# Will this change to a Trainium2 kernel pass its check?

The kernel runs 3 model parts in a row (gemma270, modernb, openelm) on the 8 cores of one Trainium2 chip. It is written with Tile and Bass and kept as a source tree under src/, which a build step joins into one file. The check builds it, runs it in the instruction-level simulator with the race detector on, and compares the outputs with a reference. The source before the change passes.

## The change

~~~diff
--- a/src/ahead.py
+++ b/src/ahead.py
@@ -1,16 +1,11 @@
 from src.common import gains, matrices
-from src.common.order import Section
 from src.modernb import enter
 from src.modernb.config import HALO, OWN
 from src.openelm import cache
-def loads(k, *left):
-    queue = k.nc.gpsimd
-    with Section(k, "left") as s:
-        queue.clobber_nop([queue.lower_ap(t[:]) for t in left])
-        s.pool(queue.keepalive_nop([queue.lower_ap(k.c.ones[:])]))
-        s.ends(pool=[*left, k.c.ones])
+def loads(k):
+    queue = k.nc.sync
     matrices.load(k, queue)
-    enter.small(k, queue, queue.partition_id())
+    enter.small(k, queue, k.pid)
     cache.small(k, queue)
 def masks(k):
     matrices.build(k)
--- a/src/gemma/order.py
+++ b/src/gemma/order.py
@@ -11,13 +11,14 @@
     pid = nc.scalar.partition_id()
     load.small(k, nc.sync, pl.norm)
     load.small(k, nc.sync, pl.knorm, pl.qnorm)
-    load.key_places(k, nc.sync)
     nc.scalar.preload_act_table_set("natural_log_exp_and_others")
     for t in pl.tok.values():
         load.rows(k, t, nc.scalar, pid)
         load.turns(k, t, nc.scalar, pid)
-    load.row_places(k, nc.scalar, pid)
     k.stream.send(3)
+    k.pid = nc.sync.partition_id()
+    load.key_places(k, nc.sync)
+    load.row_places(k, nc.sync, k.pid)
 def enter(k):
     pl, bank = k.g, k.arena.bank
     consts.build(k)
@@ -53,8 +54,7 @@
         kv.turn(k, l, b)
     send(k, l, b)
     k.stream.send(after=[b.ks, b.vs])
-    if l == 0:
-        ahead.loads(k, b.ks, b.vs)
+    if l == 1:
         ahead.masks(k)
     with Flow(k, f"g{l}_attend"):
         query.project(k, l, b, w)
@@ -62,6 +62,8 @@
         gated(k, l, a, b, w)
     k.stream.free(w.k, w.v, w.q, w.o, *w.gate, *w.up)
     k.stream.send((2, None)[l])
+    if l == 0:
+        ahead.loads(k)
     with Flow(k, f"g{l}_down"):
         down(k, l, a, b, w)
     k.stream.free(w.down)
~~~

## Review

The change moves loads from the gpsimd queue to nc.sync, drops a Section called left, moves masks to layer 1, and in src/gemma/order.py adds k.pid from nc.sync.partition_id() and moves the place loads behind stream.send(3). What does the source of src/gemma/order.py hold around these lines?

~~~text
$ cat -n src/gemma/order.py | sed -n '1,80p'
1	from functools import partial
2	from src import ahead
3	from src.common import consts, gains
4	from src.common.flow import Flow
5	from src.common.pulse import beat
6	from src.gemma import attn, gate, kv, load, norm, proj, query
7	from src.gemma.config import A, B, DOWN, ENTER, GROUPS, OUT
8	from src.modernb import enter as hand
9	def start(k):
10	    nc, pl = k.nc, k.g
11	    pid = nc.scalar.partition_id()
12	    load.small(k, nc.sync, pl.norm)
13	    load.small(k, nc.sync, pl.knorm, pl.qnorm)
14	    load.key_places(k, nc.sync)
15	    nc.scalar.preload_act_table_set("natural_log_exp_and_others")
16	    for t in pl.tok.values():
17	        load.rows(k, t, nc.scalar, pid)
18	        load.turns(k, t, nc.scalar, pid)
19	    load.row_places(k, nc.scalar, pid)
20	    k.stream.send(3)
21	def enter(k):
22	    pl, bank = k.g, k.arena.bank
23	    consts.build(k)
24	    with Flow(k, "g_enter"):
25	        beat(k, 6, 5, 4)
26	        for i, g in enumerate((pl.norm, pl.knorm, pl.qnorm)):
27	            gains.turn(k, g, bank[(2, 5, 7)[i]])
28	        load.enter(k, pl.tok[A])
29	        beat(k, 6, 2, 4)
30	        norm.gained(k, pl.tok[A], pl.norm[0])
31	        norm.root(k, pl.tok[A], (ENTER[A][2], 0))
32	        norm.pre(k, pl.tok[A])
33	        beat(k, 6, 2, 4)
34	def layer(k, l):
35	    pl, w = k.g, k.gw[l]
36	    a, b = (pl.tok[g] for g in GROUPS)
37	    if l == 0:
38	        with Flow(k, "g0_keys"):
39	            kv.project(k, l, a, w)
40	            load.angles(k, a)
41	            load.enter(k, b)
42	            kv.turn(k, l, a)
43	        send(k, l, a)
44	        load.mask(k)
45	    with Flow(k, f"g{l}_ask"):
46	        norm.gained(k, b, pl.norm[l])
47	        norm.root(k, b, ((ENTER[B][2], 0), DOWN[B][2])[l])
48	        norm.pre(k, b)
49	        query.project(k, l, a, w)
50	        kv.project(k, l, b, w)
51	        if l == 0:
52	            load.angles(k, b)
53	        kv.turn(k, l, b)
54	    send(k, l, b)
55	    k.stream.send(after=[b.ks, b.vs])
56	    if l == 0:
57	        ahead.loads(k, b.ks, b.vs)
58	        ahead.masks(k)
59	    with Flow(k, f"g{l}_attend"):
60	        query.project(k, l, b, w)
61	        attend(k, l, a, b, w)
62	        gated(k, l, a, b, w)
63	    k.stream.free(w.k, w.v, w.q, w.o, *w.gate, *w.up)
64	    k.stream.send((2, None)[l])
65	    with Flow(k, f"g{l}_down"):
66	        down(k, l, a, b, w)
67	    k.stream.free(w.down)
68	    if l == 0:
69	        send(k, 1, a)
70	def gated(k, l, a, b, w):
71	    nc, pl = k.nc, k.g
72	    gate.multiply(k, a, w, 0, False)
73	    norm.root(k, b, OUT[B][1])
74	    norm.post(k, b, OUT[B][0][0], pl.norm[2 + l])
75	    norm.gained(k, b, pl.norm[4 + l])
76	    gate.multiply(k, a, w, 0, True)
77	    gate.multiply(k, a, w, 1, False)
78	    norm.root(k, b, OUT[B][2])
79	    norm.pre(k, b)
80	    gate.multiply(k, a, w, 1, True)
~~~

The old order runs ahead.loads and ahead.masks in layer 0 at lines 56 to 58, before the attend Flow; the new one loads after stream.send(2) and builds masks in layer 1. What do loads and masks in src/ahead.py do, in full?

~~~text
$ cat -n src/ahead.py | sed -n '1,60p'
1	from src.common import gains, matrices
2	from src.common.order import Section
3	from src.modernb import enter
4	from src.modernb.config import HALO, OWN
5	from src.openelm import cache
6	def loads(k, *left):
7	    queue = k.nc.gpsimd
8	    with Section(k, "left") as s:
9	        queue.clobber_nop([queue.lower_ap(t[:]) for t in left])
10	        s.pool(queue.keepalive_nop([queue.lower_ap(k.c.ones[:])]))
11	        s.ends(pool=[*left, k.c.ones])
12	    matrices.load(k, queue)
13	    enter.small(k, queue, queue.partition_id())
14	    cache.small(k, queue)
15	def masks(k):
16	    matrices.build(k)
17	    enter.mask(k)
18	def constants(k):
19	    bank = k.arena.bank
20	    enter.angles(k, HALO, 0)
21	    enter.angles(k, OWN, 1)
22	    for i, g in enumerate((k.m.norm, k.m.norm2, k.e.norm, k.e.norm2, k.e.qnorm, k.e.knorm)):
23	        gains.turn(k, g, bank[(2, 3, 4, 7)[i % 4]])
24	    cache.angles(k, 0)
25	    cache.constants(k)
~~~

src/ahead.py shows loads and masks in full, and the Section left clobbers b.ks and b.vs and reads k.c.ones on gpsimd before the loads. How do Section, its load call and its alone flag work?

~~~text
$ cat -n src/common/order.py | sed -n '1,80p'
1	LANES = ("pe", "act", "dve", "pool", "load")
2	SETS = 2
3	class Lanes:
4	    def __init__(self, tc):
5	        self.sets = [{lane: tc.alloc_semaphore(f"s{i}_{lane}") for lane in LANES} for i in range(SETS)]
6	        self.turn = 0
7	    def next(self):
8	        self.turn += 1
9	        return self.sets[self.turn % SETS]
10	class Section:
11	    def __init__(self, k, name, alone=False):
12	        self.k, self.name, self.alone = k, name, alone
13	        self.count, self.seen, self.table = dict.fromkeys(LANES, 0), {}, {}
14	    def __enter__(self):
15	        if self.k.flow:
16	            return self
17	        self.sems = {"load": self.k.tc.alloc_semaphore(self.name)} if self.alone else self.k.lanes.next()
18	        self.guard = self.k.tc.tile_critical(name=self.name, done=self.table)
19	        self.guard.__enter__()
20	        return self
21	    def __exit__(self, *error):
22	        return None if self.k.flow else self.guard.__exit__(*error)
23	    def mark(self, lane, inst, by=1):
24	        if self.k.flow:
25	            assert lane != "load", "no loads in a flow"
26	            return lane, 0
27	        inst.then_inc(self.sems[lane], by)
28	        self.count[lane] += by
29	        return lane, self.count[lane]
30	    def pe(self, inst):
31	        return self.mark("pe", inst)
32	    def act(self, inst):
33	        return self.mark("act", inst)
34	    def dve(self, inst):
35	        return self.mark("dve", inst)
36	    def pool(self, inst):
37	        return self.mark("pool", inst)
38	    def load(self, inst):
39	        return self.mark("load", inst, 16)
40	    def wait(self, engine, *points):
41	        for lane, n in points:
42	            if self.seen.get((id(engine), lane), 0) < n:
43	                self.seen[id(engine), lane] = n
44	                engine.wait_ge(self.sems[lane], n)
45	    def done(self, point, *tensors):
46	        if self.k.flow:
47	            return
48	        lane, n = point
49	        listed = {t[:].tensor.name: t[:] for t in tensors}
50	        self.table.setdefault((self.sems[lane], n), []).extend(listed.values())
51	    def ends(self, **lanes):
52	        if self.k.flow:
53	            return
54	        for lane in LANES:
55	            if self.count[lane]:
56	                self.done((lane, self.count[lane]), *lanes.pop(lane, ()))
57	        assert not lanes, f"{self.name}: no marks on {list(lanes)}"
~~~

Section takes one of two lane sets in turn unless alone or in a flow, so the loss of left shifts the turns. src/ahead.py takes matrices from src/common and calls its load and build. What does build read and write there, on which engine?

~~~text
$ cat -n src/common/matrices.py | sed -n '1,60p'
1	from src.common import tables
2	from src.common.arena import F32, P
3	from src.common.order import Section
4	class Matrices:
5	    def __init__(self, k):
6	        put = k.arena.shelf["const"].put
7	        self.raw = k.arena.shelf["side"].put("c_square", [P, 4 * P], F32)
8	        self.block, self.turn, self.swap, self.fold = (put("c_" + n, [P, P]) for n in ("block", "turn", "swap", "fold"))
9	def load(k, queue):
10	    with Section(k, "matrices", alone=True) as s:
11	        s.load(queue.dma_start(k.sq.raw[:], k.nc.inline_tensor(tables.square(), name="t_square")[:, :]))
12	        s.ends(load=[k.sq.raw])
13	def build(k):
14	    nc, m = k.nc, k.sq
15	    with Section(k, "matrices_cast") as s:
16	        for i, dst in enumerate((m.block, m.turn, m.swap, m.fold)):
17	            s.pool(nc.gpsimd.tensor_copy(dst[:], m.raw[:, P * i : P * i + P]))
18	        s.ends(pool=[m.raw, m.block, m.turn, m.swap, m.fold])
~~~

src/ahead.py also calls enter.small and enter.mask of src/modernb/enter.py. Which tiles do small, mask and angles touch in that file?

~~~text
$ cat -n src/modernb/enter.py | sed -n '1,70p'
1	from concourse import bass, mybir
2	from src.common import gains, tables
3	from src.common.arena import half
4	from src.common.order import Section
5	from src.modernb.config import ALL, HALO, OWN, ROWS_EACH
6	ALU = mybir.AluOpType
7	def small(k, queue, pid):
8	    nc, pl = k.nc, k.m
9	    keys, rows, ends = (nc.inline_tensor(t, name=n) for t, n in ((tables.modernb_keys(), "t_mkeys"), (tables.modernb_rows(), "t_mrows"), (tables.modernb_ends(), "t_mends")))
10	    with Section(k, "m_small", alone=True) as s:
11	        for i, name in enumerate(("modernb_cos", "modernb_sin")):
12	            for dst, block in ((pl.turns[OWN], pid), (pl.turns[HALO][:64], (pid + 7) % 8), (pl.turns[HALO][64:], (pid + 1) % 8)):
13	                s.load(queue.dma_start(dst[:, i, :32], k.ins[name][bass.ds(block * 64, 64), :]))
14	        gains.load(k, s, pl.norm, queue)
15	        gains.load(k, s, pl.norm2, queue)
16	        s.load(queue.dma_start(pl.places[:, :ALL], keys[0:1, :].broadcast_to([128, ALL])))
17	        s.load(queue.dma_start(pl.places[:, ALL : 2 * ALL], ends[bass.ds(pid, 1), :].broadcast_to([128, ALL])))
18	        s.load(queue.dma_start(pl.places[:, 2 * ALL :], rows[:, :]))
19	        s.ends(load=[*pl.turns.values(), pl.norm.raw, pl.norm2.raw, pl.places])
20	def mask(k):
21	    nc, pl = k.nc, k.m
22	    gap, end, own = pl.places[:, :ALL], pl.places[:, ALL : 2 * ALL], pl.places[:, 2 * ALL :]
23	    with Section(k, "m_mask") as s:
24	        nc.gpsimd.memset(pl.odd[:], 0.0)
25	        nc.gpsimd.memset(pl.q[:], 0.0)
26	        s.wait(nc.gpsimd, s.pool(nc.gpsimd.tensor_scalar(gap, gap, own, None, ALU.subtract)))
27	        s.wait(nc.gpsimd, s.pool(nc.gpsimd.tensor_tensor(gap, gap, gap, ALU.mult)))
28	        s.wait(nc.gpsimd, s.pool(nc.gpsimd.tensor_scalar(gap, gap, 64.0**2, tables.FLOOR, ALU.is_gt, ALU.mult)))
29	        s.pool(nc.gpsimd.tensor_tensor(pl.band[:], gap, end, ALU.add))
30	        s.ends(pool=[pl.odd, pl.q, pl.places, pl.band])
31	def angles(k, n, bank):
32	    nc, pl, c, rows, at = k.nc, k.m, k.c, k.m.turns[n], HALO if n == OWN else 0
33	    copy = nc.scalar.copy if n == OWN else nc.vector.tensor_copy
34	    flat = half(k.arena.bank[bank], [2, n])
35	    copy(rows[:, :, 32:].rearrange("p i (j d) -> p i j d", d=32), rows[:, :, :32].unsqueeze(2).broadcast_to([n, 2, 3, 32]))
36	    for i in range(2):
37	        nc.tensor.transpose(flat[:, i, :], rows[:, i, :], c.ident(n))
38	    copy(pl.cos[:, at : at + n], flat[:, 0, :])
39	    copy(pl.sin[:, at : at + n], flat[:, 1, :])
40	def pick(k, t, at, count):
41	    nc, pl = k.nc, k.m
42	    with Section(k, f"m_pick_{t.g.name}") as s:
43	        s.dve(nc.vector.tensor_copy(pl.odd[:, :, at : at + count], t.x[:, :, 1 : 2 * count : 2]))
44	        s.ends(dve=[pl.odd, t.x])
45	def hand(k, bank):
46	    nc, pl, bank = k.nc, k.m, k.arena.bank[bank]
47	    with Section(k, "m_hand") as s:
48	        flat = half(bank, [5, 128])[:80]
49	        for ch in range(5):
50	            mm = nc.tensor.transpose(flat[:, ch, :], pl.odd[:, ch, :], k.c.ident())
51	        s.wait(nc.vector, s.pe(mm))
52	        s.wait(nc.vector, s.dve(nc.vector.tensor_copy(pl.hand[:, :640].rearrange("p (d c) -> p d c", c=5), flat.rearrange("p c d -> p d c"))))
53	        s.dve(nc.vector.tensor_copy(pl.hand[:, 640:], pl.hand[:, :128]))
54	        s.ends(pe=[pl.odd, k.c.eye, bank], dve=[pl.hand, bank])
55	def receive(k):
56	    pl, pattern, sizes = k.m, "R (S a) f -> S (a R) f", {"a": ROWS_EACH}
57	    k.x.scatter(
58	        "hand",
59	        (pl.own[:], pl.hand[8:72, :], pattern, sizes),
60	        (pl.halo[:64, :], pl.hand[0:64, :], pattern, sizes),
61	        (pl.halo[64:, :], pl.hand[16:80, :], pattern, sizes),
62	    )
~~~

matrices.build, enter.mask and the loads write shelf tiles. Hazards: lane-set parity, a stalled sync queue, the loads and masks against their readers. The queue code is not yet read. Which files make up src/, so that the stream can be found?

~~~text
$ wc -l src/*
     1 src/NAME
    25 src/ahead.py
   206 src/build.py
    64 src/common/arena.py
    26 src/common/consts.py
    16 src/common/exchange.py
   127 src/common/flow.py
    35 src/common/gains.py
    18 src/common/matrices.py
    26 src/common/norms.py
    57 src/common/order.py
    10 src/common/pulse.py
    72 src/common/stream.py
    34 src/common/tables.py
    55 src/gemma/attn.py
    27 src/gemma/config.py
    22 src/gemma/gate.py
    38 src/gemma/kv.py
    63 src/gemma/load.py
    22 src/gemma/norm.py
   148 src/gemma/order.py
    75 src/gemma/plan.py
    24 src/gemma/proj.py
    43 src/gemma/query.py
    10 src/gemma/rows.py
    27 src/kernel.py
    12 src/main.py
    60 src/modernb/attn.py
    16 src/modernb/config.py
    62 src/modernb/enter.py
    45 src/modernb/mlp.py
    36 src/modernb/norm.py
    50 src/modernb/order.py
    30 src/modernb/out.py
    49 src/modernb/plan.py
    60 src/modernb/qkv.py
    60 src/openelm/attn.py
    53 src/openelm/cache.py
    18 src/openelm/config.py
    61 src/openelm/mlp.py
    46 src/openelm/order.py
    26 src/openelm/out.py
    62 src/openelm/plan.py
    88 src/openelm/qkv.py
    16 src/schedule.py
  2121 total
~~~

The same hazards stand open, the sync queue among them. On which queue does the weight stream send, and what do send, after and free wait for?

~~~text
$ cat -n src/common/stream.py | sed -n '1,72p'
1	from src.common.arena import BF16
2	RING, PIECE, WINDOW = 8, 2560, 6
3	class Load:
4	    def __init__(self, tensor, dst, src, span):
5	        self.tensor, self.dst, self.src, self.span = tensor, dst, src, span
6	        count, parts = dst.shape[1:3]
7	        size = (span.stop - span.start) // count
8	        step, cut = max(1, PIECE // size), -(-size // PIECE)
9	        cuts = [slice(parts * i // cut, parts * (i + 1) // cut) for i in range(cut)]
10	        self.pieces = [(slice(i, min(i + step, count)), part) for i in range(0, count, step) for part in cuts]
11	class Stream:
12	    def __init__(self, k):
13	        self.k, self.shelf, self.loads, self.sent, self.piece, self.live = k, k.arena.shelf["ring"], [], 0, 0, {}
14	        self.sems = [k.tc.alloc_semaphore(f"stream{i}") for i in range(RING)]
15	    def plan(self, name, shape, src, rows=slice(None), view=None):
16	        size = 2
17	        for n in shape[1:]:
18	            size *= n
19	        if self.shelf.at + size > self.shelf.end:
20	            self.shelf.reopen()
21	        first = self.shelf.at
22	        tensor = self.shelf.put(name, shape, BF16)
23	        self.loads.append(Load(tensor, view(tensor[:]) if view else tensor[rows], src, range(first, self.shelf.at)))
24	        return tensor
25	    def ready(self, most, pieces):
26	        out = []
27	        for load in self.loads[self.sent : self.sent + (most or len(self.loads))]:
28	            held = [other for name, other in self.live.items() if name != load.tensor.name]
29	            if any(load.span.start < other.stop and other.start < load.span.stop for other in held):
30	                break
31	            self.live[load.tensor.name] = load.span
32	            while load.pieces and len(out) != pieces:
33	                out.append((load, load.pieces.pop(0)))
34	            if load.pieces:
35	                break
36	            self.sent += 1
37	        return out
38	    def send(self, most=None, after=(), pieces=None):
39	        nc, table, under_way = self.k.nc, {}, []
40	        todo = self.ready(most, pieces)
41	        if not todo:
42	            return
43	        with self.k.tc.tile_critical(name=f"stream{self.piece}", done=table):
44	            if after:
45	                nc.sync.clobber_nop([nc.sync.lower_ap(t[:]) for t in after])
46	            for load, piece in todo:
47	                if len(under_way) >= WINDOW:
48	                    nc.sync.wait_ge(*under_way[-WINDOW])
49	                sem = self.sems[self.piece % RING]
50	                under_way.append((sem, 16 * sum(sem is other for other, _ in under_way) + 16))
51	                nc.sync.dma_start(load.dst[:, *piece], load.src[:, *piece]).then_inc(sem, 16)
52	                table[under_way[-1]] = [load.tensor[:]]
53	                self.piece += 1
54	            table[under_way[0]].extend(t[:] for t in after)
55	    def hold(self, *tensors):
56	        sem, nc = self.sems[self.piece % RING], self.k.nc
57	        self.piece += 1
58	        with self.k.tc.tile_critical(name="hold", done={(sem, 1): [t[:] for t in tensors]}):
59	            nc.sync.keepalive_nop([nc.sync.lower_ap(t[:]) for t in tensors]).then_inc(sem, 1)
60	    def end(self):
61	        assert self.sent == len(self.loads), f"not loaded: {[load.tensor.name for load in self.loads[self.sent :]]}"
62	    def free(self, *tensors):
63	        for tensor in tensors:
64	            del self.live[tensor.name]
65	def packed(matrix, rows=128):
66	    return matrix.rearrange("(p c) n -> p c n", p=rows)
67	def blocks(matrix, rows=128):
68	    return matrix.rearrange("(c p) n -> p c n", p=rows)
69	def groups(matrix, each, rows=128):
70	    return matrix.rearrange("(c p e) n -> p c e n", p=rows, e=each)
71	def grouped(each):
72	    return lambda t: t.rearrange("p (c e) n -> p c e n", e=each)
~~~

The remaining layer order decides lane parity and tile lifetimes. What do attend, down, send and the end of the gemma part do in src/gemma/order.py?

~~~text
$ cat -n src/gemma/order.py | sed -n '80,148p'
80	    gate.multiply(k, a, w, 1, True)
81	    nc.scalar.preload_act_table_set("gelu_apprx_tanh_and_others")
82	    gate.both(k, b, w, 0)
83	    for i in range(a.g.turns):
84	        gate.gelu(k, a, i)
85	    for i in range(b.g.turns):
86	        gate.gelu(k, b, i)
87	        if i + 1 < b.g.turns:
88	            gate.both(k, b, w, i + 1)
89	    nc.scalar.preload_act_table_set("natural_log_exp_and_others")
90	def down(k, l, a, b, w):
91	    pl = k.g
92	    proj.down(k, l, a, w)
93	    proj.down(k, l, b, w, range(2))
94	    norm.root(k, a, DOWN[A][1])
95	    norm.post(k, a, DOWN[A][0][0], pl.norm[6 + l])
96	    if l == 0:
97	        norm.gained(k, a, pl.norm[1])
98	    else:
99	        hand.pick(k, a, 8, 32)
100	    proj.down(k, l, b, w, range(2, 5))
101	    if l == 0:
102	        norm.root(k, a, DOWN[A][2])
103	        norm.pre(k, a)
104	    norm.root(k, b, DOWN[B][1])
105	    norm.post(k, b, DOWN[B][0][0], pl.norm[6 + l])
106	    if l == 0:
107	        kv.project(k, 1, a, k.gw[1])
108	        kv.turn(k, 1, a)
109	    else:
110	        hand.pick(k, b, 40, 32)
111	        hand.hand(k, 4)
112	def send(k, l, t):
113	    pl, name = k.g, f"g{l}{t.g.name}"
114	    k.x.gather(name + "k", (pl.keys[l][t.g][:].rearrange("p r e n -> p r (e n)"), t.ks[:].rearrange("p e n -> p (e n)"), "R p f -> S p R f", {}))
115	    k.x.gather(name + "v", (pl.vals[l][t.g][:], t.vs[:], "R (c p) f -> S (R p) c f", {"p": 16}))
116	def attend(k, l, a, b, w):
117	    pl, of = k.g, {i: t for t in (a, b) for i in t.g.tiles}
118	    score, mix = ({i: partial(f, k, l, of[i], i) for i in of} for f in (attn.score, attn.mix))
119	    top, keep = ({i: partial(f, k, of[i], i) for i in of} for f in (attn.top, attn.keep))
120	    soft, scale, turn = ({i: partial(f, k, i) for i in of} for f in (attn.soft, attn.scale, attn.turn))
121	    query.roots(k, l, a)
122	    score[0](), score[1]()
123	    query.roots(k, l, b)
124	    score[4](A)
125	    top[0](), soft[0](), top[1](), soft[1]()
126	    beat(k, 4, 4, 4)
127	    scale[0](), turn[0]()
128	    beat(k, 4, 2, 4)
129	    scale[1](), turn[1]()
130	    score[3](A), mix[0](), keep[0](), mix[1](), keep[1]()
131	    score[4](B), score[3](B)
132	    top[4](), soft[4](), top[3](), soft[3]()
133	    if l:
134	        proj.out(k, l, a, w)
135	    scale[4](), turn[4](), scale[3]()
136	    score[2]()
137	    if not l:
138	        proj.out(k, l, a, w)
139	    norm.root(k, a, OUT[A][1])
140	    mix[4](), top[2](), soft[2](), keep[4]()
141	    turn[3](), scale[2]()
142	    norm.post(k, a, OUT[A][0][0], pl.norm[2 + l])
143	    mix[3](), keep[3](), turn[2]()
144	    norm.gained(k, a, pl.norm[4 + l])
145	    mix[2](), keep[2]()
146	    norm.root(k, a, OUT[A][2])
147	    norm.pre(k, a)
148	    proj.out(k, l, b, w)
~~~

The place loads move behind stream.send(3). Who reads g_places and g_place, and in which Section or flow do load.enter, load.angles and load.mask stand?

~~~text
$ cat -n src/gemma/load.py | sed -n '1,63p'
1	from concourse import bass, mybir
2	from src.common import gains, tables
3	from src.common.arena import half
4	from src.common.order import Section
5	from src.gemma.config import CH, ENTER
6	ALU = mybir.AluOpType
7	def rows(k, t, queue, pid):
8	    with Section(k, f"g_rows_{t.g.name}", alone=True) as s:
9	        pick(s, k.ins["gemma270_x"], t, queue, pid, t.rows[:])
10	        s.ends(load=[t.rows])
11	def turns(k, t, queue, pid):
12	    with Section(k, f"g_turns_{t.g.name}", alone=True) as s:
13	        for i, name in enumerate(("gemma270_cos", "gemma270_sin")):
14	            pick(s, k.ins[name], t, queue, pid, t.turns[:, i])
15	        s.ends(load=[t.turns])
16	def pick(s, src, t, queue, pid, dst):
17	    src = src[:, :].rearrange("(i r q) d -> i (r q) d", r=8, q=2)
18	    first, last = t.g.first // 2, (t.g.first + t.n) // 2
19	    s.load(queue.dma_start(dst, src[first:last, bass.ds(pid * 2, 2), :]))
20	def small(k, queue, *which):
21	    with Section(k, f"g_small_{which[0].raw.name}", alone=True) as s:
22	        for g in which:
23	            gains.load(k, s, g, queue)
24	        s.ends(load=[g.raw for g in which])
25	def key_places(k, queue):
26	    with Section(k, "g_key_places", alone=True) as s:
27	        keys = k.nc.inline_tensor(tables.gemma_keys(), name="t_keys")
28	        s.load(queue.dma_start(k.g.places[:], keys[0:1, :].broadcast_to([128, 256])))
29	        s.ends(load=[k.g.places])
30	def row_places(k, queue, pid):
31	    with Section(k, "g_row_places", alone=True) as s:
32	        own = k.nc.inline_tensor(tables.gemma_rows(), name="t_rows")
33	        s.load(queue.dma_start(k.g.place[:], own[bass.ds(pid, 1), :].rearrange("o p -> p o"), allow_slow_non_contiguous=True))
34	        s.ends(load=[k.g.place])
35	def mask(k):
36	    nc, pl = k.nc, k.g
37	    with Section(k, "g_mask") as s:
38	        s.pool(nc.gpsimd.tensor_scalar(pl.causal[:], pl.places[:], pl.place[:], tables.FLOOR, ALU.is_gt, ALU.mult))
39	        s.ends(pool=[pl.causal, pl.places, pl.place])
40	def enter(k, t):
41	    nc, n, bank = k.nc, t.n, k.arena.bank[ENTER[t.g][0]]
42	    with Section(k, f"g_enter_{t.g.name}") as s:
43	        flat = half(bank, [CH, 2, n // 2])
44	        for c in range(CH):
45	            for q in range(2):
46	                mm = nc.tensor.transpose(flat[:, c, q, :], t.rows[:, q, c::CH], k.c.ident(n // 2))
47	        s.wait(nc.vector, s.pe(mm))
48	        s.dve(nc.vector.tensor_copy(t.x[:].rearrange("p c (i q) -> p c i q", q=2), flat.rearrange("p c q i -> p c i q")))
49	        s.ends(pe=[t.rows, k.c.eye, bank], dve=[t.x, bank])
50	def angles(k, t):
51	    nc, n, bank = k.nc, t.n, k.arena.bank[ENTER[t.g][1]]
52	    with Section(k, f"g_angles_{t.g.name}") as s:
53	        flat = half(bank, [2, 2, n // 2])
54	        for i in range(2):
55	            for q in range(2):
56	                mm = nc.tensor.transpose(flat[:, i, q, :], t.turns[:, i, q, :], k.c.ident(n // 2))
57	        s.wait(nc.vector, s.pe(mm))
58	        paired = [a.rearrange("p (i q) -> p i q", q=2) for a in (t.cos[:], t.sin[:, 0, :], t.sin[:, 1, :])]
59	        cos, sin = (flat[:, i].rearrange("p q i -> p i q") for i in range(2))
60	        nc.vector.tensor_copy(paired[0], cos)
61	        nc.vector.tensor_copy(paired[2], sin)
62	        s.dve(nc.vector.tensor_scalar(paired[1], sin, -1.0, None, ALU.mult))
63	        s.ends(pe=[t.turns, k.c.eye, bank], dve=[t.cos, t.sin, bank])
~~~

The lane-set parity is still open. How do the docs say tile_critical treats reused semaphores, clears and done entries?

~~~text
$ grep -rnE 'done=|done table|reuse|semaphore race|SemaphoreRace|cleared|partition_id|clobber_nop|keepalive_nop' docs
(library or docs, not printed)
~~~

In docs/trainium-docs/programming-models/02-tile.md the grep pointed, among other lines, to lines 118 to 180. What do those say of shared semaphores and raw tensors in done sections?

~~~text
$ cat -n docs/trainium-docs/programming-models/02-tile.md | sed -n '133,186p'
(library or docs, not printed)
~~~

02-tile.md takes the values of listed semaphores from the section's entry, so the shifted lane-set turns look safe. Whether the queues keep their written order is still open. What does src/schedule.py set, and does it name section positions or engines that the change moves?

~~~text
$ cat -n src/schedule.py | sed -n '1,16p'
1	from src.common import exchange
2	from src.gemma import order as gemma
3	from src.kernel import Kernel, destinations
4	from src.modernb import order as modernb
5	from src.openelm import order as openelm
6	def run(tc, ins, outs):
7	    with tc.manual_schedule():
8	        k = Kernel(tc, ins, outs)
9	        with exchange.open_all(tc, destinations(k)) as collective:
10	            k.x = exchange.Exchange(collective)
11	            gemma.start(k)
12	            gemma.enter(k)
13	            for l in range(2):
14	                gemma.layer(k, l)
15	            modernb.layer(k)
16	            openelm.layer(k)
~~~

src/schedule.py puts all in manual_schedule, so each engine keeps its written order. The life of the sync pid register stays open. Does the changed kernel pass the check?

## Verdict

1. The change moves three load groups from gpsimd to sync, behind the layer 0 send; masks move to layer 1, Section left goes, and the place loads follow stream.send(3).
2. Lost wait: left delayed gpsimd until b.ks and b.vs were free; stream.send(after=...) remains.
3. Readers: g_mask comes after the place loads; matrices_cast and m_mask follow the loads in program order; hand.pick (order.py 99) follows the odd memset. Outside a flow, g_mask, matrices_cast and m_mask list their tiles in ends; hand.pick runs in the Flow g1_down, where ends returns at once.
4. Counts: without the Section left the turns of the two lane sets shift; this looks safe.
5. Blocking: manual_schedule keeps written order. Sync waits at send(2) for layer 0 work; masks on pool wait for sync later, and nothing of layer 0 waits for masks. No cycle is seen.
6. Open: the life of the sync pid register. It weighs little, so a pass is likely.

Forecast: passes.

## The check

~~~text
tile_stack_gemma270_modernb_openelm.py: 43 modules, 1956 lines
Relative error of output 0 in the simulator: 5.705e-03
Relative error of output 1 in the simulator: 6.535e-03
Relative error of output 2 in the simulator: 6.937e-03
1 passed
~~~

## What the pass rests on

The verdict run passed. In the changed source the mask work is written behind the loads: ahead.loads now stands after the g0_attend Flow while ahead.masks stands before the attend Flow of layer 1. Does the check stop when masks are written one layer earlier, ahead of the loads?

In src/gemma/order.py the test l == 1 puts ahead.masks behind ahead.loads, which is now written after the layer 0 attend Flow. src/schedule.py runs everything in manual_schedule. With the test l == 0 the Section matrices_cast copies c_square before the Section matrices has loaded it, and m_mask reads m_places before m_small. So the kernel should fail with a bad read of uninitialized bytes, likely of c_square on gpsimd.

~~~diff
--- a/src/gemma/order.py
+++ b/src/gemma/order.py
@@ -54,7 +54,7 @@
         kv.turn(k, l, b)
     send(k, l, b)
     k.stream.send(after=[b.ks, b.vs])
-    if l == 1:
+    if l == 0:
         ahead.masks(k)
     with Flow(k, f"g{l}_attend"):
         query.project(k, l, b, w)
~~~

The build likely succeeds and the simulator stops on a bad read: the first gpsimd tensor_copy in src/common/matrices.py line 17 reads c_square while it is uninitialized, in layer 0.

~~~text
tile_stack_gemma270_modernb_openelm.py: 43 modules, 1956 lines
E   concourse.bass_interp.WorkerFailure: Worker process crashed during simulation: 4 (exit code 1), 6 (exit code 1), 8 (exit code 1)
E   Worker 4 raised RuntimeError: Attempt to read data for sbuf tensor timed_kernel/c_square_99 (id: 10) accessed memory that's uninitialized [len(self.mem_ids) = 227]
E   caused by RuntimeError: in instruction I-800: OpDebugInfo(OpDebugInfoData { op_name: None, tensorizer_id: None, filename: Some("tile_stack_gemma270_modernb_openelm.py"), lineno: Some(306), bass_funcname: Some("common_matrices__build"), kernel_name: Some("test_tile_stack_gemma270_modernb_openelm:timed_kernel"), 
E   (The other workers' errors are in this exception's `raised`, and on stderr.)
1 failed
~~~

## Why

In src/gemma/order.py the change writes ahead.loads after the g0_attend Flow of layer 0 and ahead.masks in layer 1. So the Section matrices, which loads c_square on nc.sync, is still written before matrices_cast, which copies it on gpsimd. The changed kernel passed. With only the test for ahead.masks set to l == 0, worker 4 raised a read of uninitialized c_square in common_matrices__build. That bears out this order for c_square. The runs do not show the same for m_places, and they do not isolate the removal of the Section left, the shifted turns of the lane sets or k.pid. To carry away: in this kernel the versions that wrote the load of c_square before its copy passed, and the one that wrote the copy first failed.

Read before the verdict: src/gemma/order.py:1-80, src/ahead.py:1-60, src/common/order.py:1-80, src/common/matrices.py:1-60, src/modernb/enter.py:1-70, src/common/stream.py:1-72, src/gemma/order.py:80-148, src/gemma/load.py:1-63, docs/trainium-docs/programming-models/02-tile.md:133-186, src/schedule.py:1-16.
